# Will this change to a Trainium2 kernel pass its check?

The kernel runs 4 model parts in a row (deberta, vae, musicgen, opt350) on the 8 cores of one Trainium2 chip. It is written with Tile and Bass and kept as a source tree under src/, which a build step joins into one file. The check builds it, runs it in the instruction-level simulator with the race detector on, and compares the outputs with a reference. The source before the change passes.

## The change

~~~diff
--- /dev/null
+++ b/src/common/counters.py
@@ -0,0 +1,17 @@
+class Counter:
+    def __init__(self, tc, name):
+        self.sem, self.n, self.seen = tc.alloc_semaphore(name), 0, {}
+    def mark(self, inst):
+        inst.then_inc(self.sem, 1)
+        self.n += 1
+        return self.n
+    def wait(self, engine, n):
+        if n > self.seen.get(id(engine), 0):
+            self.seen[id(engine)] = n
+            engine.wait_ge(self.sem, n)
+def done(counters, tiles, early=()):
+    out = {(c.sem, c.n): list(tiles) for c in counters}
+    for c, n, some in early:
+        out[(c.sem, n)] = out.get((c.sem, n), []) + list(some)
+    return out
+
--- a/src/deberta/attention.py
+++ b/src/deberta/attention.py
@@ -1,118 +1,159 @@
 from src.common.consts import EVEN, ODD
-from src.common.env import ACT, ALU, BF, F32
+from src.common.counters import Counter, done
+from src.common.env import ACT, ALU, BF
 from src.deberta.config import E, MAIN0, RT, T
-PARTS = ((0, 1024, "sa"), (1024, 256, "sb"))
 SPLIT = 4
 class Unit:
     def __init__(self, head, q, bias):
-        self.head, self.q, self.bias, self.ps = head, q, bias, []
+        self.head, self.q, self.bias = head, q, bias
 class Attention:
-    def __init__(self, env, kt, v):
-        self.env, self.kt, self.v, self.acc = env, kt, v, None
-    def scores(self, u, part):
-        at, n, role = PARTS[part]
-        ps = self.env.banks(role)
-        for c in range(0, n, 512):
-            w = min(512, n - c)
-            self.env.nc.tensor.matmul(ps[:, c : c + w], lhsT=u.q, rhs=self.kt[:, at + c : at + c + w], start=True, stop=True)
-        u.ps.append(ps)
+    def __init__(self, env, kt, v, others):
+        self.env, self.kt, self.v = env, kt, v
+        new = lambda n: [env.arena(n), env.arena(n)]
+        self.s, self.p, self.pt, self.m = new("d_s"), new("d_p"), new("d_pT"), new("d_mixn")
+        self.low, self.inv = new("d_low"), env.arena("d_inv")
+        self.wide, self.narrow = [env.banks("sa"), env.banks("sa")], env.banks("sb")
+        self.early, self.late, self.acc = env.banks("t", BF), env.banks("t", BF), env.banks("o")
+        self.c = {n: Counter(env.tc, f"att_{n}") for n in ("wide", "narrow", "half", "min", "exp", "early", "late", "copied", "lcopied", "product", "div", "inv", "store")}
+        self.tiles = [kt, v, *self.s, *self.p, *self.pt, *self.m, *self.low, self.inv, *self.wide, self.narrow, self.early, self.late, self.acc, *others]
+    def scores_wide(self, u):
+        c, pe, ps = self.c, self.env.nc.tensor, self.wide[u.i % 2]
+        c["half"].wait(pe, u.i - 1)
+        for at in (0, 512):
+            last = pe.matmul(ps[:, at : at + 512], lhsT=u.q, rhs=self.kt[:, at : at + 512], start=True, stop=True)
+        c["wide"].mark(last)
+    def scores_narrow(self, u):
+        c, pe = self.c, self.env.nc.tensor
+        c["min"].wait(pe, u.i)
+        c["narrow"].mark(pe.matmul(self.narrow[:, :256], lhsT=u.q, rhs=self.kt[:, 1024:1280], start=True, stop=True))
     def minimum(self, u):
-        nc, env = self.env.nc, self.env
-        u.s, u.low = env.arena("d_s"), 3.0e38
-        for (at, n, _), ps in zip(PARTS, u.ps):
-            m = env.small((1,), F32, "row_min")
-            nc.vector.tensor_tensor_reduce(
-                out=u.s[:, at : at + n], in0=ps[:, :n], in1=u.bias[:, at : at + n], scale=1.0, scalar=u.low,
-                op0=ALU.add, op1=ALU.min, accum_out=m[:],
-            )
-            u.low = m[:]
+        c, dve, s, low = self.c, self.env.nc.vector, self.s[u.i % 2], self.low[u.i % 2]
+        args = dict(scale=1.0, op0=ALU.add, op1=ALU.min)
+        c["exp"].wait(dve, u.i - 1)
+        c["wide"].wait(dve, u.i + 1)
+        first = dve.tensor_tensor_reduce(out=s[:, :1024], in0=self.wide[u.i % 2][:], in1=u.bias[:, :1024], scalar=3.0e38, accum_out=low[:, 0:1], **args)
+        c["half"].mark(first)
+        c["narrow"].wait(dve, u.i + 1)
+        c["half"].wait(dve, u.i + 1)
+        last = dve.tensor_tensor_reduce(out=s[:, 1024:], in0=self.narrow[:, :256], in1=u.bias[:, 1024:], scalar=low[:, 0:1], accum_out=low[:, 1:2], **args)
+        c["min"].mark(last)
     def weights(self, u):
-        u.p, u.pt = self.env.arena("d_p"), self.env.arena("d_pT")
-        self.env.nc.scalar.activation(out=u.p[:], in_=u.s[:], func=ACT.Exp, bias=u.low, scale=-1.0)
-    def turn(self, u, lo, hi, ps=None):
-        ps = ps if ps is not None else self.env.banks("t", BF)
-        for r in range(lo, hi):
-            self.env.nc.tensor.transpose(ps[:, 128 * (r - lo) : 128 * (r - lo + 1)], u.p[:, 128 * r : 128 * (r + 1)], self.env.consts.ident[:])
-        return ps[:, : 128 * (hi - lo)]
+        c, act = self.c, self.env.nc.scalar
+        c["late"].wait(act, u.i - 1)
+        c["min"].wait(act, u.i + 1)
+        c["exp"].mark(act.activation(out=self.p[u.i % 2][:], in_=self.s[u.i % 2][:], func=ACT.Exp, bias=self.low[u.i % 2][:, 1:2], scale=-1.0))
+    def turn_early(self, u, ended):
+        c, pe, ident, n = self.c, self.env.nc.tensor, self.env.consts.ident, u.i if u else self.units
+        c["copied"].wait(pe, n)
+        c["store"].wait(pe, c["store"].n)
+        if u:
+            c["exp"].wait(pe, u.i + 1)
+            for r in range(SPLIT):
+                last = pe.transpose(self.early[:, 128 * r : 128 * (r + 1)], self.p[u.i % 2][:, 128 * r : 128 * (r + 1)], ident[:])
+        if ended:
+            c["div"].wait(pe, ended.number + 1)
+            for i, v in enumerate(ended.units):
+                at = 128 * (SPLIT + i)
+                last = pe.transpose(self.early[E * v.head : E * (v.head + 1), at : at + 128], self.m[ended.number % 2][:, i, :], ident[:])
+        c["early"].mark(last)
+    def turn_late(self, u):
+        c, pe = self.c, self.env.nc.tensor
+        c["lcopied"].wait(pe, u.i)
+        for r in range(SPLIT, RT):
+            last = pe.transpose(self.late[:, 128 * (r - SPLIT) : 128 * (r - SPLIT + 1)], self.p[u.i % 2][:, 128 * r : 128 * (r + 1)], self.env.consts.ident[:])
+        c["late"].mark(last)
+    def copy_early(self, u):
+        c, dve = self.c, self.env.nc.vector
+        c["early"].wait(dve, u.i + 1)
+        c["product"].wait(dve, u.i - 1)
+        c["copied"].mark(dve.tensor_copy(out=self.pt[u.i % 2][:, : 128 * SPLIT], in_=self.early[:, : 128 * SPLIT]))
+    def copy_late(self, u):
+        c, act = self.c, self.env.nc.scalar
+        c["late"].wait(act, u.i + 1)
+        c["product"].wait(act, u.i - 1)
+        c["lcopied"].mark(act.copy(out=self.pt[u.i % 2][:, 128 * SPLIT :], in_=self.late[:, : 128 * (RT - SPLIT)]))
     def product(self, u):
-        if u.slot == 0:
-            self.acc = self.env.banks("o")
-        out = self.acc[:, 65 * u.slot : 65 * u.slot + 65]
+        c, pe = self.c, self.env.nc.tensor
+        c["div"].wait(pe, u.batch.number)
+        c["copied"].wait(pe, u.i + 1)
+        c["lcopied"].wait(pe, u.i + 1)
         for r in range(RT):
-            self.env.nc.tensor.matmul(out, lhsT=u.pt[:, 128 * r : 128 * (r + 1)], rhs=self.v[:, r, u.head, :], start=r == 0, stop=r == RT - 1)
-    def divide(self, n):
-        nc, env = self.env.nc, self.env
+            last = pe.matmul(self.acc[:, 65 * u.slot : 65 * u.slot + 65], lhsT=self.pt[u.i % 2][:, 128 * r : 128 * (r + 1)], rhs=self.v[:, r, u.head, :], start=r == 0, stop=r == RT - 1)
+        c["product"].mark(last)
+    def divide(self, batch, last_unit):
+        c, dve, n = self.c, self.env.nc.vector, len(batch.units)
+        c["product"].wait(dve, last_unit + 1)
         acc = self.acc[:, : 65 * n].rearrange("p (u c) -> p u c", c=65)
-        inv = env.small((4,), F32, "row_inv")
-        nc.vector.reciprocal(inv[:, :n], acc[:, :, E])
-        m = env.arena("d_mixn")
-        nc.vector.tensor_tensor(out=m[:, :n, :], in0=acc[:, :, 0:E], in1=inv[:, :n].unsqueeze(2).to_broadcast([128, n, E]), op=ALU.mult)
-        return m
-    def finish(self, ps, m, units):
-        for i, u in enumerate(units):
-            at = 128 * (SPLIT + i)
-            self.env.nc.tensor.transpose(ps[E * u.head : E * (u.head + 1), at : at + 128], m[:, i, :], self.env.consts.ident[:])
-        return ps[:, 128 * SPLIT :]
-    def run(self, batches, meanwhile):
-        env, nc, flat, ending = self.env, self.env.nc, [], None
-        for units, store in batches:
-            for i, u in enumerate(units):
-                u.slot, u.end = i, (units, store) if i == len(units) - 1 else None
+        c["inv"].mark(dve.reciprocal(self.inv[:, :n], acc[:, :, E]))
+        c["inv"].wait(dve, batch.number + 1)
+        c["div"].mark(dve.tensor_tensor(out=self.m[batch.number % 2][:, :n, :], in0=acc[:, :, 0:E], in1=self.inv[:, :n].unsqueeze(2).to_broadcast([128, n, E]), op=ALU.mult))
+    def store(self, batch):
+        c, act = self.c, self.env.nc.scalar
+        c["early"].wait(act, c["early"].n)
+        c["copied"].wait(act, c["copied"].n)
+        for inst in batch.store(self.early[:, 128 * SPLIT :]):
+            c["store"].mark(inst)
+        batch.stored = c["store"].n
+    def run(self, batches, main):
+        flat, ended = [], None
+        for number, b in enumerate(batches):
+            b.number = number
+            for slot, u in enumerate(b.units):
+                u.i, u.slot, u.batch = len(flat), slot, b
                 flat.append(u)
+        self.units = len(flat)
         get = lambda i: flat[i] if 0 <= i < len(flat) else None
-        for i in range(-2, len(flat) + 2):
-            ahead, following, now, behind = get(i + 2), get(i + 1), get(i), get(i - 1)
-            if now:
-                self.weights(now)
-            if following:
-                self.minimum(following)
-            if ahead:
-                self.scores(ahead, 0)
-            if now or ending:
-                bank = env.banks("t", BF)
-            if now:
-                early = self.turn(now, 0, SPLIT, bank)
-            if ending:
-                done = self.finish(bank, *ending[:2])
-            if now:
-                nc.vector.tensor_copy(out=now.pt[:, : 128 * SPLIT], in_=early)
-            if ahead:
-                self.scores(ahead, 1)
-            if i in meanwhile:
-                meanwhile[i]()
-            if behind:
-                nc.scalar.copy(out=behind.pt[:, 128 * SPLIT :], in_=behind.late)
-                self.product(behind)
-            if ending:
-                ending[2](done)
-                ending = None
-            if now:
-                now.late = self.turn(now, SPLIT, RT)
-            if behind and behind.end:
-                units, store = behind.end
-                ending = (self.divide(len(units)), units, store)
+        keys = {}
+        with self.env.tc.tile_critical(name="attention", done=keys):
+            for i in range(-2, len(flat) + 2):
+                ahead, following, now, behind = get(i + 2), get(i + 1), get(i), get(i - 1)
+                if now:
+                    self.weights(now)
+                if following:
+                    self.minimum(following)
+                if ahead:
+                    self.scores_wide(ahead)
+                if now or ended:
+                    self.turn_early(now, ended)
+                if now:
+                    self.copy_early(now)
+                if ahead:
+                    self.scores_narrow(ahead)
+                if behind:
+                    self.copy_late(behind)
+                    self.product(behind)
+                if ended:
+                    self.store(ended)
+                    ended = None
+                if now:
+                    self.turn_late(now)
+                if behind and behind.slot == len(behind.batch.units) - 1:
+                    ended = behind.batch
+                    self.divide(ended, behind.i)
+            early = [(self.c["store"], batches[main - 1].stored, [batches[0].send])]
+            keys.update(done(self.c.values(), self.tiles + [batches[-1].send], early))
+class Batch:
+    def __init__(self, units, store, send):
+        self.units, self.store, self.send = units, store, send
 def forwards(x):
     return x.rearrange("p (a b) -> p a b", b=128)[:, :, ::-1]
-def batches(env, q, tables, send, send_rest, sent):
+def batches(env, q, tables, send, send_rest):
     ta, tb, tr = (tables[n] for n in "abr")
-    nc, col = env.nc, env.consts.col
-    def store_a(first, then=lambda: None):
-        def store(ps):
-            nc.scalar.copy(out=send[0:E, first : first + 4, :], in_=forwards(ps[0:E, 0:512]))
-            then()
-        return store
+    act, col = env.nc.scalar, env.consts.col
+    def store_a(first):
+        return lambda ps: [act.copy(out=send[0:E, first : first + 4, :], in_=forwards(ps[0:E, :]))]
+    def halves(out, src):
+        return [act.activation(out=out(4 * h), in_=src, func=ACT.Copy, scale=col(mask, E, 128)) for h, mask in ((0, EVEN), (1, ODD))]
+    def rest_rows(lo, hi, first, n):
+        return send_rest[lo:hi, first : first + n, :].rearrange("p s t -> p (s t)").rearrange("p (a b) -> p a b", b=128)
     def store_b(ps):
-        t = env.arena("d_qtmp")[:].rearrange("p (s t) -> p s t", s=4)[E:128]
-        nc.scalar.copy(out=t, in_=forwards(ps[E:128, 0:512]))
-        for half, mask in ((0, EVEN), (1, ODD)):
-            nc.gpsimd.tensor_scalar_mul(send[E:128, 4 * half : 4 * half + 4, :], t, col(mask, E, 128))
+        return halves(lambda first: send[E:128, first : first + 4, :], forwards(ps[E:128, :]))
     def store_rest(ps):
-        rows = lambda lo, hi, first, n: send_rest[lo:hi, first : first + n, :].rearrange("p s t -> p (s t)").rearrange("p (a b) -> p a b", b=128)
-        nc.scalar.copy(out=rows(0, E, 0, 8), in_=forwards(ps[0:E, 0:256]))
-        for half, mask in ((0, EVEN), (1, ODD)):
-            nc.vector.tensor_scalar_mul(rows(E, 128, 4 * half, 4), forwards(ps[E:128, 256:384]), col(mask, E, 128))
+        a = act.copy(out=rest_rows(0, E, 0, 8), in_=forwards(ps[0:E, 0:256]))
+        return [a, *halves(lambda first: rest_rows(E, 128, first, 4), forwards(ps[E:128, 256:384]))]
     a = [Unit(0, q.a[:, MAIN0 + 128 * k : MAIN0 + 128 * (k + 1)], ta[:, 896 - 128 * k : 896 - 128 * k + T]) for k in range(8)]
     b = [Unit(1, q.b[:, 128 * k : 128 * (k + 1)], tb[:, 384 - 128 * k : 384 - 128 * k + T]) for k in range(4)]
     rest = [Unit(0, q.a[:, 128 * k : 128 * (k + 1)], ta[:, 1152 - 128 * k : 1152 - 128 * k + T]) for k in range(2)]
-    return [(a[0:4], store_a(0)), (b, store_b), (a[4:8], store_a(4, sent)), ([*rest, Unit(1, q.b[:, 512:640], tr[:, 0:T])], store_rest)]
+    rest.append(Unit(1, q.b[:, 512:640], tr[:, 0:T]))
+    return [Batch(a[0:4], store_a(0), send), Batch(b, store_b, send), Batch(a[4:8], store_a(4), send), Batch(rest, store_rest, send_rest)]
 
--- a/src/deberta/layer.py
+++ b/src/deberta/layer.py
@@ -63,16 +63,17 @@
             inp.negate(self.tables[n])
     def attend(self):
         env = self.env
-        att = Attention(env, self.kt, self.v)
+        self.q.rest()
         send, send_rest = env.arena("d_send"), env.arena("d_send_rest")
         self.mix_main, self.mix_rest = env.arena("d_mix"), env.arena("d_mix_rest")
         x = Exchange(env, [self.mix_main[:], self.mix_rest[:]], sems=2)
         self.load_rest()
-        def sent():
-            x.scatter(self.mix_main[:], send[:].rearrange("p s t -> p (s t)"), 0)
-        att.run(batches(env, self.q, self.tables, send, send_rest, sent), {6: self.q.rest, 9: self.cols.turn})
+        att = Attention(env, self.kt, self.v, [self.q.a, self.q.b, *self.tables.values(), env.consts.ident, env.consts.rank])
+        att.run(batches(env, self.q, self.tables, send, send_rest), 3)
+        x.scatter(self.mix_main[:], send[:].rearrange("p s t -> p (s t)"), 0)
         x.scatter(self.mix_rest[:], send_rest[:].rearrange("p s t -> p (s t)"), 1)
         x.close()
+        self.cols.turn()
         self.main = Main(env, self.mlp_w, self.cols, self.vectors)
         self.rest = Rest(env, self.mlp_w, self.cols)
         env.nc.scalar.preload_act_table(ACT.Gelu_apprx_tanh)
--- a/src/deberta/plan.py
+++ b/src/deberta/plan.py
@@ -21,6 +21,8 @@
     Buf("d_s", (T,), F32, "d_att", "d_att", 2),
     Buf("d_p", (T,), BF, "d_att", "d_att", 2),
     Buf("d_pT", (T,), BF, "d_att", "d_att", 2),
+    Buf("d_low", (2,), F32, "d_att", "d_att", 2),
+    Buf("d_inv", (4,), F32, "d_att", "d_att"),
     Buf("d_mixn", (4, 64), BF, "d_att", "d_att", 2),
     Buf("d_send", (8, OWN_MAIN), BF, "d_att", "d_att"),
     Buf("d_send_rest", (8, OWN_REST), BF, "d_att", "d_att"),
~~~

## Review

The change replaces the tile-ordered attention loop by one critical section with hand-made counters. Which files make up src/, so that the arena, the banks and the attention callers can be located?

~~~text
$ wc -l src/*
    1 src/NAME
  206 src/build.py
   50 src/common/arena.py
   52 src/common/consts.py
   19 src/common/env.py
   64 src/common/exchange.py
   33 src/common/heads.py
   81 src/common/norms.py
   23 src/common/products.py
   16 src/common/routes.py
   48 src/common/stream.py
   16 src/common/weave.py
  117 src/deberta/attention.py
    7 src/deberta/config.py
   84 src/deberta/inputs.py
   81 src/deberta/layer.py
   56 src/deberta/mlp.py
   44 src/deberta/plan.py
   66 src/deberta/project.py
   60 src/deberta/rest.py
   21 src/main.py
    7 src/musicgen/config.py
  110 src/musicgen/layer.py
   34 src/musicgen/plan.py
   22 src/musicgen/weights.py
   69 src/opt350/attention.py
    7 src/opt350/config.py
   66 src/opt350/layer.py
   39 src/opt350/plan.py
   23 src/opt350/weights.py
  101 src/schedule.py
    1 src/stages.py
   77 src/vae/attention.py
    6 src/vae/config.py
   10 src/vae/conv.py
   60 src/vae/groups.py
  110 src/vae/layer.py
   40 src/vae/plan.py
   37 src/vae/weights.py
 1964 total
~~~

The changed code calls tile_critical with a done dictionary. Which pages and lines of docs/ describe tile_critical, its entry, its exit and the done argument?

~~~text
$ grep -rnE 'tile_critical|done=' docs
(library or docs, not printed)
~~~

The list of src/ gave src/common/arena.py 50 lines, which env.arena in the change likely uses. How does the arena place the two buffers of a double-buffered name?

~~~text
$ cat -n src/common/arena.py | sed -n '1,50p'
1	from concourse import mybir
2	from src.common.env import F32
3	ALIGN = 32
4	class Buf:
5	    def __init__(self, name, cols, dtype, first, last, bufs=1):
6	        self.name, self.cols, self.dtype, self.bufs = name, tuple(cols), dtype, bufs
7	        self.first, self.last = first, last
8	        n = mybir.dt.size(dtype)
9	        for c in self.cols:
10	            n *= c
11	        self.slot = -(-n // ALIGN) * ALIGN
12	        self.size = self.slot * bufs
13	def place(bufs, stages, limit):
14	    at = {s: i for i, s in enumerate(stages)}
15	    span = {b.name: (at[b.first], at[b.last]) for b in bufs}
16	    assert len(span) == len(bufs), "two buffers share a name"
17	    order = sorted(bufs, key=lambda b: (-(b.size * (1 + span[b.name][1] - span[b.name][0])), -b.size, b.name))
18	    placed, offsets = [], {}
19	    for b in order:
20	        lo, hi = span[b.name]
21	        busy = sorted((o, o + n) for o, n, l, h in placed if l <= hi and lo <= h)
22	        offset = 0
23	        for a, z in busy:
24	            if a - offset >= b.size:
25	                break
26	            offset = max(offset, z)
27	        assert offset + b.size <= limit, f"no room for {b.name}: {b.size} bytes from {offset}, limit {limit}"
28	        placed.append((offset, b.size, lo, hi))
29	        offsets[b.name] = offset
30	    return offsets
31	def peaks(bufs, stages):
32	    at = {s: i for i, s in enumerate(stages)}
33	    return {s: sum(b.size for b in bufs if at[b.first] <= i <= at[b.last]) for i, s in enumerate(stages)}
34	class Arena:
35	    def __init__(self, env, pool, bufs, stages, limit):
36	        self.pool, self.env = pool, env
37	        self.bufs = {b.name: b for b in bufs}
38	        self.offsets = place(bufs, stages, limit)
39	        self.top = max(self.offsets[b.name] + b.size for b in bufs)
40	    def __call__(self, name):
41	        b = self.bufs[name]
42	        return self.pool.tile([128, *b.cols], b.dtype, name=name, offset=self.offsets[name], bufs=b.bufs)
43	class Banks:
44	    BANK = 2048
45	    def __init__(self, pool, roles):
46	        self.pool, self.roles = pool, roles
47	    def __call__(self, role, dtype=F32, cols=None):
48	        first, width, slots = self.roles[role]
49	        cols = cols or width * self.BANK // mybir.dt.size(dtype)
50	        return self.pool.tile([128, cols], dtype, name=f"ps_{role}", tag=f"ps_{role}", offset=first * self.BANK, bufs=slots)
~~~

The list of src/ gave src/schedule.py 101 lines, likely the place of the stage order and the pools. How are env.banks roles, PSUM banks and the arena built there?

~~~text
$ cat -n src/schedule.py | sed -n '1,80p'
1	from concourse.bass import MemoryType
2	from src.common.arena import Arena, Banks
3	from src.common.consts import Consts, buffers
4	from src.common.stream import Stream
5	from src.common.weave import Filler
6	from src.deberta import layer as deberta
7	from src.deberta.config import MAIN0, T
8	from src.deberta.plan import BUFFERS as DEBERTA
9	from src.musicgen import layer as musicgen
10	from src.musicgen.plan import BUFFERS as MUSICGEN
11	from src.opt350 import layer as opt350
12	from src.opt350.plan import BUFFERS as OPT350
13	from src.stages import STAGES
14	from src.vae import layer as vae
15	from src.vae.config import HALO, KC, OWN
16	from src.vae.plan import BUFFERS as VAE
17	SMALL_SLOTS = 4
18	ARENA_BYTES = 188 * 1024
19	ROLES = {
20	    "t": (0, 1, 2),
21	    "o": (2, 1, 1),
22	    "sb": (3, 1, 1),
23	    "sa": (4, 2, 2),
24	    "a": (2, 1, 2),
25	    "g": (2, 1, 1),
26	    "r": (3, 1, 1),
27	    "m": (4, 1, 4),
28	    "w": (4, 1, 4),
29	}
30	def run_all(env):
31	    tc = env.tc
32	    with (
33	        tc.tile_pool(name="small", bufs=SMALL_SLOTS) as small,
34	        tc.tile_pool(name="arena", bufs=1) as arena,
35	        tc.tile_pool(name="banks", bufs=1, space=MemoryType.PSUM) as banks,
36	        tc.manual_schedule(),
37	    ):
38	        env.small_pool = small
39	        env.arena = Arena(env, arena, [*buffers(STAGES[0], STAGES[-1]), *DEBERTA, *VAE, *MUSICGEN, *OPT350], STAGES, ARENA_BYTES)
40	        env.banks = Banks(banks, ROLES)
41	        stages(env)
42	def stages(env):
43	    d, v, m, o = deberta.Layer(env), vae.Layer(env), musicgen.Layer(env), opt350.Layer(env)
44	    env.stream = Stream(env)
45	    d.load_first()
46	    env.consts = Consts(env)
47	    env.consts.warm(env, 8)
48	    hold = env.stream.hold
49	    d.project()
50	    d.attend()
51	    hold(d.mix_main[:])
52	    v.w.convs()
53	    v.w.projections()
54	    m.weights.outputs()
55	    d.main.attention_output(d.mix_main, d.own_main)
56	    v.prepare()
57	    d.main.up()
58	    rest = Filler(env.tc)
59	    rest.add(d.rest.attention_output(d.mix_rest, d.own_rest))
60	    d.main.down(rest.step)
61	    rest.drain()
62	    v.w.turn()
63	    v.share_first(d.main.t, d.cols["g_m"], d.cols["b_m"])
64	    rest.add(d.rest.mlp())
65	    d.main.result(v.xh[:, :, HALO : HALO + OWN], KC)
66	    rest.step(2)
67	    hold(v.got[:8])
68	    m.weights.source()
69	    v.first(rest.step)
70	    rest.step(2)
71	    hold(v.got[:8])
72	    m.weights.projections()
73	    v.second(rest.step)
74	    rest.add(v.w.turn_keys(), first=True)
75	    rest.step(5)
76	    hold(v.all[:])
77	    m.weights.mlp()
78	    o.weights.early()
79	    y0_main = d.collect(d.main)
80	    v.attention(rest.step)
~~~

The documents search pointed to the Tile page under docs/trainium-docs/programming-models, lines 86 to 160 and 330. What orders does a section with done= keep at its entry and at its exit, and what does it refuse or leave to the kernel?

~~~text
$ cat -n docs/trainium-docs/programming-models/02-tile.md | sed -n '80,159p'
(library or docs, not printed)
~~~

The Tile page said that done= makes body instructions wait for earlier work on their tensors, and holds following work that hinges on what the body does with a listed tile until that tile's value is reached; its numbered hand-over list was cut. Hazards so far: lost waits on PSUM and SBUF tiles, engine identity in Counter.seen, send under count 4, per-partition scale on ScalarE. What does the kernel's half of the list demand?

~~~text
$ cat -n docs/trainium-docs/programming-models/02-tile.md | sed -n '160,200p'
(library or docs, not printed)
~~~

Counter.seen is keyed by id(engine), so it is safe if nc.vector, nc.scalar and nc.tensor give one lasting object each. Where does lib/concourse set these attributes or properties?

~~~text
$ grep -rnE 'self\.(vector|scalar|tensor) *[:=]|def (vector|scalar|tensor)\(self|^    (vector|scalar|tensor):' lib/concourse
(library or docs, not printed)
~~~

The change lists 13 semaphores and one critical section. Which lines of src/ already use critical sections, semaphores, the tile names d_qtmp, d_send, or the turn of the column vectors?

~~~text
$ grep -rnE 'tile_critical|alloc_semaphore|then_inc|wait_ge|def turn|d_qtmp|d_send|batches|\.attend|row_min|row_inv' src
src/deberta/layer.py:3:from src.deberta.attention import Attention, batches
src/deberta/layer.py:67:        send, send_rest = env.arena("d_send"), env.arena("d_send_rest")
src/deberta/layer.py:73:        att.run(batches(env, self.q, self.tables, send, send_rest, sent), {6: self.q.rest, 9: self.cols.turn})
src/deberta/project.py:28:        self.a, self.b, self.t = env.arena("d_qa"), env.arena("d_qb"), env.arena("d_qtmp")
src/deberta/plan.py:13:    Buf("d_qtmp", (512,), F32, "d_in", "d_att"),
src/deberta/plan.py:25:    Buf("d_send", (8, OWN_MAIN), BF, "d_att", "d_att"),
src/deberta/plan.py:26:    Buf("d_send_rest", (8, OWN_REST), BF, "d_att", "d_att"),
src/deberta/attention.py:23:            m = env.small((1,), F32, "row_min")
src/deberta/attention.py:32:    def turn(self, u, lo, hi, ps=None):
src/deberta/attention.py:46:        inv = env.small((4,), F32, "row_inv")
src/deberta/attention.py:56:    def run(self, batches, meanwhile):
src/deberta/attention.py:58:        for units, store in batches:
src/deberta/attention.py:96:def batches(env, q, tables, send, send_rest, sent):
src/deberta/attention.py:105:        t = env.arena("d_qtmp")[:].rearrange("p (s t) -> p s t", s=4)[E:128]
src/vae/attention.py:24:def turn_rows(env, x, rows, which, engine=None):
src/vae/weights.py:21:    def turn_keys(self):
src/vae/weights.py:30:    def turn(self):
src/schedule.py:50:    d.attend()
src/common/stream.py:6:        self.sems = [env.tc.alloc_semaphore(f"load_{i}") for i in range(RING)]
src/common/stream.py:13:        with env.tc.tile_critical(name=f"load{self.count}", done={(sem, 16 * len(copies)): list(tiles)}):
src/common/stream.py:15:                queue.dma_start(out=out, in_=in_).then_inc(sem, 16)
src/common/stream.py:40:    def turn(self):
~~~

The engine search pointed to lib/concourse/bass_core_rust.pyi lines 1161 to 1165, where scalar, tensor and vector are getters of the Bass object. Do the comments there show whether each getter hands back one lasting object, on which id(engine) in Counter.seen depends?

~~~text
$ cat -n lib/concourse/bass_core_rust.pyi | sed -n '1120,1185p'
(library or docs, not printed)
~~~

The stub says that the engine objects are stored once by set_engines, which settles the identity question. The src search showed load sections with own semaphores in src/common/stream.py. What ring of semaphores, engines and Columns.turn banks stand there?

~~~text
$ cat -n src/common/stream.py | sed -n '1,48p'
1	from src.common.env import BF
2	RING = 24
3	class Stream:
4	    def __init__(self, env):
5	        self.env = env
6	        self.sems = [env.tc.alloc_semaphore(f"load_{i}") for i in range(RING)]
7	        self.count = 0
8	    def load(self, tiles, copies, queue=None):
9	        env = self.env
10	        sem = self.sems[self.count % RING]
11	        self.count += 1
12	        queue = queue or env.nc.sync
13	        with env.tc.tile_critical(name=f"load{self.count}", done={(sem, 16 * len(copies)): list(tiles)}):
14	            for out, in_ in copies:
15	                queue.dma_start(out=out, in_=in_).then_inc(sem, 16)
16	    def hold(self, t):
17	        sync = self.env.nc.sync
18	        sync.keepalive_nop([sync.lower_ap(t)])
19	def rows_first(env, name, ap, queue=None):
20	    t = env.arena(name)
21	    env.stream.load([t], [(t[:], ap.rearrange("(k p) n -> p k n", p=128))], queue)
22	    return t
23	class Columns:
24	    def __init__(self, env, name, rows):
25	        self.env, self.name, self.rows, self.at, self.used = env, name, rows, {}, 0
26	        self.tile, self.copies = env.arena(name), []
27	    def add(self, key, vec):
28	        n = vec.shape[0] // 128
29	        self.at[key] = (self.used, n)
30	        self.copies.append((self.tile[self.used : self.used + n, :], vec.rearrange("(k p) -> k p", p=128)))
31	        self.used += n
32	        assert self.used <= self.rows
33	    def add_halves(self, key, first, second):
34	        self.at[key] = (self.used, 1)
35	        for h, vec in enumerate((first, second)):
36	            self.copies.append((self.tile[self.used : self.used + 1, 64 * h : 64 * (h + 1)], vec.unsqueeze(0)))
37	        self.used += 1
38	    def load(self, queue=None):
39	        self.env.stream.load([self.tile], self.copies, queue)
40	    def turn(self):
41	        env, n = self.env, self.used
42	        ps = env.banks("t", BF, 128)
43	        env.nc.tensor.transpose(ps[:, :n], self.tile[:n, :], env.consts.ident[:n, :n])
44	        self.t = env.arena(self.name + "T")
45	        env.nc.vector.tensor_copy(out=self.t[:, :n], in_=ps[:, :n])
46	    def __getitem__(self, key):
47	        lo, n = self.at[key]
48	        return self.t[:, lo : lo + n]
~~~

The stream file showed a ring of 24 load semaphores and turn() on a bank of role t. Hazard still open: activation with func Copy and a per-partition scale. Does the passing source already use func Copy with a per-partition scale, and which scale arguments does src/ give to activation?

~~~text
$ grep -rnE 'ACT\.(Copy|Identity|Exp)|scalar\.mul|act\.activation' src
src/opt350/attention.py:47:    nc.scalar.activation(out=p[:], in_=s[:BH, : S + 1], func=ACT.Exp, bias=low[:], scale=-1.0, accum_out=total[:])
src/deberta/inputs.py:52:        self.nc.scalar.activation(out=t[:], in_=t[:], func=ACT.Copy, scale=-1.0)
src/deberta/project.py:23:        self.env.nc.scalar.activation(out=self.t[:, lo : lo + n], in_=ps[:, :n], func=ACT.Identity, bias=self.bias, scale=1.0)
src/deberta/project.py:36:        self.env.nc.scalar.activation(out=out, in_=backwards(ps[0:E, :n]), func=ACT.Identity, bias=self.neg[0:E, :], scale=-SCALE)
src/deberta/attention.py:31:        self.env.nc.scalar.activation(out=u.p[:], in_=u.s[:], func=ACT.Exp, bias=u.low, scale=-1.0)
src/musicgen/layer.py:16:            nc.scalar.activation(out=t[:], in_=ps, func=ACT.Copy, scale=scale or 1.0)
src/musicgen/layer.py:94:        nc.scalar.preload_act_table(ACT.Exp)
src/vae/layer.py:56:        convolve(env, self.w.taps[0], silu, OWN + 2, lambda o, ps: nc.scalar.activation(out=self.y[:, o, :], in_=ps, func=ACT.Identity, bias=self.w.first[:, o : o + 1], scale=1.0))
src/vae/layer.py:69:        nc.scalar.preload_act_table(ACT.Exp)
src/vae/layer.py:87:                nc.scalar.activation(out=h[:, k, :], in_=self.x2[:, k, :], func=ACT.Identity, bias=b[:, k : k + 1], scale=a[:, k : k + 1])
src/vae/attention.py:9:        env.nc.scalar.activation(out=out, in_=ps, func=ACT.Identity, bias=column, scale=1.0)
src/vae/attention.py:19:            nc.scalar.activation(out=q2[:, o, :], in_=ps, func=ACT.Copy, scale=neg[:, o : o + 1])
src/vae/attention.py:47:        nc.scalar.activation(out=p[:, 512 * h : 512 * (h + 1)], in_=ps[:], func=ACT.Exp, bias=lowest[:], scale=-1.0, accum_out=total[:, h : h + 1])
src/vae/attention.py:63:    nc.scalar.activation(out=m[:, 256:512], in_=o[:, 256:512], func=ACT.Copy, scale=inv[:])
src/vae/attention.py:73:                nc.scalar.activation(out=mt[:, k, :], in_=src, func=ACT.Identity, bias=bk, scale=ak)
src/common/heads.py:20:        nc.scalar.activation(out=p[:, h, :], in_=s, func=ACT.Exp, bias=low[:, h : h + 1], scale=-1.0, accum_out=total[:, h : h + 1])
src/common/norms.py:26:    env.nc.scalar.activation(out=outs[1], in_=halves[1], func=ACT.Identity, bias=shift, scale=rs)
src/common/norms.py:40:                    nc.scalar.activation(out=out[:, i, :], in_=src, func=ACT.Identity, bias=b, scale=g)
~~~

vae/attention.py lines 19 and 63 already give Copy a per-partition scale, which closes that hazard. One counter mark per group relies on an engine completing its instructions in order. Which docs lines state how PE, DVE and ACT order accesses within one engine?

~~~text
$ grep -rnE 'same engine|in program order|completes? in order|complete out of order|finish out of order|out-of-order|then_inc.*(earlier|previous|last)|row tiles?.*(order|bank|concurr|parallel)|number of semaphores|[0-9]+ semaphores' docs
(library or docs, not printed)
~~~

The tensor-engine page line 405 and the PSUM page line 210 have PE matmuls finish in program order, though line 210 leaves open whether PSUM writes on different tiles do, so one mark after a PE group likely suffices. The semaphore count stays open and is weighed as unlikely to fire. What does the check print for the changed kernel?

## Verdict

1. The change puts attention in one raw critical section. Tile ordered these accesses before; thirteen counters in the diff do so now. Tile page line 153 has Tile order the body behind earlier work on its tensors, and following work that hinges on what the body does with a listed tile behind that tile's value; line 169 leaves the order within the body to the kernel.
2. PSUM: scores_wide(u) waits half >= u.i-1, scores_narrow min >= u.i, turn_early copied and store, turn_late lcopied >= u.i, product div >= batch.number. Each names the last reader of the bank. schedule.py lines 20 to 23 keep the roles on separate banks.
3. SBUF: s and low wait for exp of unit u-2, p for late, pT for product. Rewriting m and inv follows PE's early mark through copy_early. VectorE waits itself for half and inv.
4. A single mark per PE group is likely enough: tensor-engine page line 405, with the reservation of PSUM page line 210 for different tiles.
5. Cycle: each wait meets a mark of the same step or an earlier one, ahead on its engine.
6. send: marks 1+2+1 = 4, so the key (store, 4) covers its three batches; the rest ends at 4+3 = 7. Engine objects are stored once (stub lines 1144 to 1165).
7. q.rest() now precedes the section; Copy with a column scale exists in vae/attention.py line 63.
8. Open: the limit of semaphore ids was not read. The heaviest risk, a lost wait, should not fire.

Forecast: passes.

## The check

~~~text
tile_stack_deberta_vae_musicgen_opt350.py: 38 modules, 1857 lines
Relative error of output 0 in the simulator: 3.900e-03
Relative error of output 1 in the simulator: 4.738e-03
Relative error of output 2 in the simulator: 5.710e-03
Relative error of output 3 in the simulator: 1.149e-02
1 passed
~~~

## What the pass rests on

The check passed with relative errors from 3.900e-03 to 1.149e-02, so the forecast held. The narrow bank of role sb has one slot, guarded by the min wait in scores_narrow. Do the documents show how the simulator's race detector treats a wait for count n when the semaphore has already gone beyond n?

~~~text
$ grep -rnE 'RaceCondition|SemaphoreRace|race detector|detect_race' docs
(library or docs, not printed)
~~~

The documents did not show how a wait meets a later count, but the PSUM page line 206 says unordered accesses of two engines to one bank and quadrant raise PsumBankConflict. Which library lines relate that name to RaceCondition and SemaphoreRace?

~~~text
$ grep -rnE 'PsumBankConflict|RaceCondition|SemaphoreRace' lib/concourse
(library or docs, not printed)
~~~

lib/concourse/race_detector.pyi lines 41 to 44 make PsumBankConflict and SemaphoreRace kinds of RaceCondition. Does the changed src/deberta/attention.py hold exactly one line with the min wait of the tensor engine, and which other waits precede the narrow matmul there?

~~~text
$ grep -rnE '\.wait\(pe|narrow|pe\.(matmul|transpose)' src/deberta/attention.py
15:        self.wide, self.narrow = [env.banks("sa"), env.banks("sa")], env.banks("sb")
17:        self.c = {n: Counter(env.tc, f"att_{n}") for n in ("wide", "narrow", "half", "min", "exp", "early", "late", "copied", "lcopied", "product", "div", "inv", "store")}
18:        self.tiles = [kt, v, *self.s, *self.p, *self.pt, *self.m, *self.low, self.inv, *self.wide, self.narrow, self.early, self.late, self.acc, *others]
21:        c["half"].wait(pe, u.i - 1)
23:            last = pe.matmul(ps[:, at : at + 512], lhsT=u.q, rhs=self.kt[:, at : at + 512], start=True, stop=True)
25:    def scores_narrow(self, u):
27:        c["min"].wait(pe, u.i)
28:        c["narrow"].mark(pe.matmul(self.narrow[:, :256], lhsT=u.q, rhs=self.kt[:, 1024:1280], start=True, stop=True))
36:        c["narrow"].wait(dve, u.i + 1)
38:        last = dve.tensor_tensor_reduce(out=s[:, 1024:], in0=self.narrow[:, :256], in1=u.bias[:, 1024:], scalar=low[:, 0:1], accum_out=low[:, 1:2], **args)
47:        c["copied"].wait(pe, n)
48:        c["store"].wait(pe, c["store"].n)
50:            c["exp"].wait(pe, u.i + 1)
52:                last = pe.transpose(self.early[:, 128 * r : 128 * (r + 1)], self.p[u.i % 2][:, 128 * r : 128 * (r + 1)], ident[:])
54:            c["div"].wait(pe, ended.number + 1)
57:                last = pe.transpose(self.early[E * v.head : E * (v.head + 1), at : at + 128], self.m[ended.number % 2][:, i, :], ident[:])
61:        c["lcopied"].wait(pe, u.i)
63:            last = pe.transpose(self.late[:, 128 * (r - SPLIT) : 128 * (r - SPLIT + 1)], self.p[u.i % 2][:, 128 * r : 128 * (r + 1)], self.env.consts.ident[:])
77:        c["div"].wait(pe, u.batch.number)
78:        c["copied"].wait(pe, u.i + 1)
79:        c["lcopied"].wait(pe, u.i + 1)
81:            last = pe.matmul(self.acc[:, 65 * u.slot : 65 * u.slot + 65], lhsT=self.pt[u.i % 2][:, 128 * r : 128 * (r + 1)], rhs=self.v[:, r, u.head, :], start=r == 0, stop=r == RT - 1)
121:                    self.scores_narrow(ahead)
~~~

Line 27 is the min wait of the tensor engine, once in the file. Of the printed waits on pe, line 21 reaches the half mark of the unit two back and line 50 its own exp mark; neither reaches the reduce at line 38 of the unit before. Does the race detector report that pair once line 27 is gone?

Line 27 of src/deberta/attention.py holds the next unit's narrow matmul back until the vector engine's second reduce at line 38 has read the same bank for the unit before. Role sb has one slot, so each unit writes that one bank. Without the wait, unit 1's matmul at line 28 can overwrite the scores of unit 0 before or while line 38 reads them. The wait at line 36 orders the read after its own matmul and does not hold the next one back. The run should stop with the race detector's report on this pair.

~~~diff
--- a/src/deberta/attention.py
+++ b/src/deberta/attention.py
@@ -24,7 +24,6 @@
         c["wide"].mark(last)
     def scores_narrow(self, u):
         c, pe = self.c, self.env.nc.tensor
-        c["min"].wait(pe, u.i)
         c["narrow"].mark(pe.matmul(self.narrow[:, :256], lhsT=u.q, rhs=self.kt[:, 1024:1280], start=True, stop=True))
     def minimum(self, u):
         c, dve, s, low = self.c, self.env.nc.vector, self.s[u.i % 2], self.low[u.i % 2]
~~~

Likely a data race: the build should succeed, and the race detector should stop the run with a RaceCondition or its kind PsumBankConflict on the ps_sb bank, between the matmul at line 28 and the reduce at line 38.

~~~text
tile_stack_deberta_vae_musicgen_opt350.py: 38 modules, 1856 lines
E   concourse.bass_interp.WorkerRaceCondition: Worker process crashed during simulation: 1 (exit code 1), 2 (exit code 1), 3 (exit code 1), 4 (exit code 1), 5 (exit code 1), 6 (exit code 1), 7 (exit code 1), 8 (exit code 1)
E   Worker 1 raised bass_rust.PsumBankConflict: PSUM bank conflict (core 0): DVE READ(ps_sb_527) and the earlier PE WRITE(ps_sb_527) both use PSUM bank 3, partitions 0-31, and nothing orders them: the earlier instruction is PE instruction #336 and engine DVE is only synchronized with PE instructions through #333. Two engines may not access one 2048-byte PSUM bank within the same 32-partition quadrant at the same time, reads included and whether or not their bytes overlap (here partitions 0-127 on PE and 0-127 on DVE): the bank is one single-ported RAM per partition and the hardware does not arbitrate. On trn2 the NEFF runs to completion and NRT reports TRAINIUM_NC_ERROR_TYPE_PSUM_COLLISION (NRT_EXEC_COMPLETED_WITH_ERR, code 1004), a colliding read can return corrupted data and a colliding Activation or DVE write is mostly dropped; measured for every pairing of a PE write, an Activation read or write and a DVE read or write in one block, clean across quadrants and across banks. Order the two with a semaphore wait, or put them on different banks. (neuron-cc's scheduler fences such pair
E   Prior Instruction I-543 :  PE Matmult out=[dt.float32@ps_sb_527_set:[[512, 128], [1, 256]]] in=[dt.bfloat16@d_kT_290_set+1024:[[1280, 128], [1, 256]], dt.bfloat16@d_qa_291_set+384:[[1280, 128], [1, 128]]] start_tensor_calc=True stop_tensor_calc=True tile_size=(128, 128) tile_position=(0, 0)  update:S[att_narrow]++1 layer=timed_kernel
E   Current Instruction I-540 : DVE TENSOR_TENSOR_REDUCE_ADD_MIN wait:S[att_half]>=1 out=[dt.float32@d_s_514_set+1024:[[1280, 128], [1, 256]], dt.float32@d_low_522_set+1:[[2, 128], [1, 1]]] in=[dt.float32@ps_sb_527_set:[[512, 128], [1, 256]], dt.bfloat16@d_bias_a_170_set+1920:[[2432, 128], [1, 256]], dt.float32@d_low_522_set:[[2, 128], [1, 1]], 1] isa_opcode=174 verify=True op_name=TENSOR_TENSOR_REDUCE_ADD_MIN rd1_en=True subdim=0 shape=CustomDveShape.TTSS imm2=0.0 row=1 perf_max=0 stateful=False  layer=timed_kernel
E   Prior WRITE AP: PhysicalAccessPattern(ap=[[512, 128], [1, 256]], offset=0, dtype=dt.float32, dynamic_ap_info=None, memref='ps_sb_527', memsetref='ps_sb_527_set', shape_register=None, bass_ap=None)
E   Current READ AP: PhysicalAccessPattern(ap=[[512, 128], [1, 256]], offset=0, dtype=dt.float32, dynamic_ap_info=None, memref='ps_sb_527', memsetref='ps_sb_527_set', shape_register=None, bass_ap=None)
E   Prior Instruction Traceback:
E     File "test_sim_stack_deberta_vae_musicgen_opt350.py", line 1161, in test_tile_stack_deberta_vae_musicgen_opt350
E       _rtest()
E     File "test_sim_stack_deberta_vae_musicgen_opt350.py", line 867, in test_tile_stack_deberta_vae_musicgen_opt350
E       _ret = tile_stack_deberta_vae_musicgen_opt350_kernel(tc, ins, outs)
E     File "src/main.py:21, in tile_stack_deberta_vae_musicgen_opt350_kernel
E       schedule__run_all(common_env__Env(tc, ins, outs))
E     File "src/schedule.py:41, in schedule__run_all
E       schedule__stages(env)
E     File "src/schedule.py:50, in schedule__stages
E       d.attend()
E     File "src/deberta/layer.py:72, in attend
E       att.run(deberta_attention__batches(env, self.q, self.tables, send, send_rest), 3)
E     File "src/deberta/attention.py:120, in run
E       self.scores_narrow(ahead)
E     File "src/deberta/attention.py:27, in scores_narrow
E       c["narrow"].mark(pe.matmul(self.narrow[:, :256], lhsT=u.q, rhs=self.kt[:, 1024:1280], start=True, stop=True))
E   Current Instruction Traceback:
E     File "test_sim_stack_deberta_vae_musicgen_opt350.py", line 1161, in test_tile_stack_deberta_vae_musicgen_opt350
E       _rtest()
E     File "test_sim_stack_deberta_vae_musicgen_opt350.py", line 867, in test_tile_stack_deberta_vae_musicgen_opt350
E       _ret = tile_stack_deberta_vae_musicgen_opt350_kernel(tc, ins, outs)
E     File "src/main.py:21, in tile_stack_deberta_vae_musicgen_opt350_kernel
E       schedule__run_all(common_env__Env(tc, ins, outs))
E     File "src/schedule.py:41, in schedule__run_all
E       schedule__stages(env)
E     File "src/schedule.py:50, in schedule__stages
E       d.attend()
E     File "src/deberta/layer.py:72, in attend
E       att.run(deberta_attention__batches(env, self.q, self.tables, send, send_rest), 3)
E     File "src/deberta/attention.py:112, in run
E       self.minimum(following)
E     File "src/deberta/attention.py:37, in minimum
E       last = dve.tensor_tensor_reduce(out=s[:, 1024:], in0=self.narrow[:, :256], in1=u.bias[:, 1024:], scalar=low[:, 0:1], accum_out=low[:, 1:2], **args)
...
E       return self.custom_op(
E     File "concourse/bass.py", line 1227, in custom_op
E   (The other workers' errors are in this exception's `raised`, and on stderr.)
1 failed
~~~

## Why

In src/deberta/attention.py each unit's narrow scores go into one PSUM tile of role sb, which has one slot in src/schedule.py. scores_narrow makes the tensor engine wait for att_min, which minimum marks on the vector engine's second reduce, the reader of that bank for the unit before. With that wait the check passed. With it removed, worker 1 raised PsumBankConflict on bank 3: the reduce was synchronized with PE only through #333, and the narrow matmul was #336. The runs isolate this one wait; the other counters and the values listed in done= were not tried separately.

In these runs the single sb bank held where its next matmul was ordered behind the previous unit's reduce, by Tile before the change and by att_min after it, and failed where that order was missing.

Read before the verdict: src/common/arena.py:1-50, src/schedule.py:1-80, docs/trainium-docs/programming-models/02-tile.md:80-159, docs/trainium-docs/programming-models/02-tile.md:160-200, lib/concourse/bass_core_rust.pyi:1120-1185, src/common/stream.py:1-48.
